# Will this change to a Trainium2 kernel pass its check?

The kernel runs 3 model parts in a row (tinyllama, hgrn, minicpm2) on the 8 cores of one Trainium2 chip. It is written with Tile and Bass and kept as a source tree under src/, which a build step joins into one file. The check builds it, runs it in the instruction-level simulator with the race detector on, and compares the outputs with a reference. The source before the change passes.

## The change

~~~diff
--- a/src/common/arena.py
+++ b/src/common/arena.py
@@ -1,6 +1,6 @@
 from dataclasses import dataclass
 from concourse import mybir
-from src.common.chunks import COUNT
+from src.common.chunks import COUNT, HALF, HALVES
 from src.common.epochs import INDEX
 ALIGN = 64
 LIMIT = 212_736
@@ -23,6 +23,9 @@
         return INDEX[self.born] <= INDEX[other.dies] and INDEX[other.born] <= INDEX[self.dies]
 def each(name, shape, dtype, born, dies):
     return [Buf(f"{name}{c}", shape, dtype, born, dies) for c in range(COUNT)]
+def split_col(name, born, dies):
+    out = each(name, (HALF, HALVES), mybir.dt.float32, born, dies)
+    return out + [Buf(f"{name}{c}_split", (HALF, 2, HALVES), mybir.dt.bfloat16, born, dies) for c in range(COUNT)]
 def fit(order):
     at, top, placed = {}, 0, []
     for b in order:
--- a/src/common/boxes.py
+++ b/src/common/boxes.py
@@ -4,7 +4,7 @@
 HID_TILES = 8
 PLAN = [
     *[Buf(f"box{c}{i}", (P, CORES * 2 * WIDTH), BF16, "start", "end") for c in range(COUNT) for i in range(2)],
-    *[Buf(f"row_box{c}{i}", (CORES, WIDTH), F32, "start", "end") for c in range(COUNT) for i in range(2)],
+    *[Buf(f"row_box{c}{i}", (CORES, 2, WIDTH), BF16, "start", "end") for c in range(COUNT) for i in range(2)],
     Buf("hid_box", (P, CORES * HID_TILES * WIDTH), BF16, "start", "end"),
 ]
 class Boxes:
--- a/src/common/consts.py
+++ b/src/common/consts.py
@@ -4,12 +4,10 @@
 MASKED = -1.0e30
 PLAN = [
     Buf("ident", (P, P), BF16, "start", "end"),
-    Buf("ident_f32", (P, P), F32, "start", "end"),
     Buf("mask", (P, P), BF16, "start", "t_attend"),
     Buf("turn", (P, P), BF16, "start", "m_attend"),
     Buf("ones_col", (P, 1), BF16, "start", "end"),
     Buf("minus_half", (P, 1), F32, "start", "end"),
-    Buf("ones_rows", (8, P), F32, "start", "end"),
     Buf("vec_rows", (P, P), BF16, "start", "t_mix"),
     Buf("vecs", (P, P), F32, "start", "end"),
 ]
@@ -17,16 +15,13 @@
     def __init__(self, kit):
         nc = kit.nc
         self.ident, self.mask, self.turn = kit.take("ident"), kit.take("mask"), kit.take("turn")
-        self.ones_col, self.ones_rows = kit.take("ones_col"), kit.take("ones_rows")
+        self.ones_col = kit.take("ones_col")
         self.minus_half = kit.take("minus_half")
-        nc.vector.memset(self.ones_rows[:], 1.0)
         nc.vector.memset(self.minus_half[:], -0.5)
         nc.gpsimd.memset(self.ident[:], 0.0)
         nc.gpsimd.affine_select(out=self.ident[:], in_=self.ident[:], compare_op=ALU.not_equal, fill=1.0, base=0, pattern=[[-1, P]], channel_multiplier=1)
         nc.gpsimd.memset(self.mask[:], 0.0)
         nc.gpsimd.affine_select(out=self.mask[:], in_=self.mask[:], compare_op=ALU.is_ge, fill=MASKED, base=0, pattern=[[-1, P]], channel_multiplier=1)
-        self.ident_f32 = kit.take("ident_f32")
-        nc.vector.tensor_copy(self.ident_f32[:], self.ident[:])
         nc.vector.memset(self.ones_col[:], 1.0)
         for half in (0, 64):
             lo, hi = slice(half, half + 32), slice(half + 32, half + 64)
--- a/src/common/exchange.py
+++ b/src/common/exchange.py
@@ -4,7 +4,7 @@
 MOVES = 48
 SPREAD = "R p j t -> S p R j t"
 DEAL = "R p S j t -> S p R j t"
-ROWS = "R p t -> S (R p) t"
+ROWS = "R p d t -> S (R p) d t"
 class Line:
     def __init__(self, tc, boxes):
         self.tc = tc
--- a/src/common/norms.py
+++ b/src/common/norms.py
@@ -12,29 +12,38 @@
     nc = kit.nc
     nc.vector.tensor_scalar(out, sums, scale, EPS, ALU.mult, ALU.add)
     nc.gpsimd.tensor_tensor(out, out, kit.consts.minus_half[0 : out.shape[0]].to_broadcast(list(out.shape)), ALU.pow)
+def split(kit, value, out):
+    kit.nc.vector.tensor_copy(out[:, 0], value)
+    kit.nc.vector.tensor_sub(out[:, 1], value, out[:, 0])
 def square_sums(kit, squares, row):
     nc = kit.nc
     ps = kit.bank("tr", [1, row.shape[-1]])
     for i, sq in enumerate(squares):
         nc.tensor.matmul(ps[:], kit.consts.ones_col[0 : sq.shape[0], :], sq, start=i == 0, stop=i == len(squares) - 1)
-    nc.vector.tensor_copy(row, ps[:])
+    split(kit, ps[:], row)
 class Factors:
-    def __init__(self, kit, sums, col, out, width):
-        self.kit, self.part_sums, self.col, self.out, self.width = kit, sums, col, out, width
+    def __init__(self, kit, sums, name, out, width):
+        self.kit, self.part_sums, self.out, self.width = kit, sums, out, width
+        self.col, self.halves = kit.take(name), kit.take(f"{name}_split")
     def sums(self):
         kit, (n, parts) = self.kit, self.col.shape
         ps = kit.bank("tr", [n, parts])
+        senders = self.part_sums.shape[0]
         for i in range(parts):
-            lhsT = self.part_sums[:, i * n : (i + 1) * n]
-            kit.nc.tensor.matmul(ps[:, i : i + 1], lhsT, kit.consts.ones_rows[0 : lhsT.shape[0], 0:1], start=True, stop=True)
-        finish(kit, self.col, ps[:], 1.0 / self.width)
+            for half in range(2):
+                lhsT = self.part_sums[:, half, i * n : (i + 1) * n]
+                kit.nc.tensor.matmul(ps[:, i : i + 1], lhsT, kit.consts.ones_col[0:senders, :], start=half == 0, stop=half == 1)
+        finish(kit, self.col[:], ps[:], 1.0 / self.width)
+        split(kit, self.col[:], self.halves)
     def spread(self):
-        spread(self.kit, self.col, self.out)
-def spread(kit, col, out):
+        spread(self.kit, self.halves, self.out[:])
+def spread(kit, halves, out):
     nc = kit.nc
-    n, parts = col.shape
+    n, _, parts = halves.shape
     ps = kit.bank("tr", [P, parts * n])
     for i in range(parts):
-        nc.tensor.matmul(ps[:, i * n : (i + 1) * n], col[:, i : i + 1].to_broadcast([n, P]), kit.consts.ident_f32[0:n, 0:n], start=True, stop=True)
+        for half in range(2):
+            lhsT = halves[:, half, i : i + 1].to_broadcast([n, P])
+            nc.tensor.matmul(ps[:, i * n : (i + 1) * n], lhsT, kit.consts.ident[0:n, 0:n], start=half == 0, stop=half == 1)
     nc.scalar.copy(out, ps[:])
 
--- a/src/hgrn/ffn.py
+++ b/src/hgrn/ffn.py
@@ -13,7 +13,7 @@
 def gate_up(kit, c):
     gx_all, ss_all = kit.kept["h_feed"][c]
     rstd, hid = kit.take(f"h_rstd{c}"), kit.take(f"h_hid{c}")
-    factors = norms.Factors(kit, ss_all[0:OWNERS, :], kit.take(f"h_rstd_col{c}"), rstd, D)
+    factors = norms.Factors(kit, ss_all[0:OWNERS], f"h_rstd_col{c}", rstd, D)
     feed = [(k, gx_all[:, k // 2, k % 2, :]) for k in range(KT)]
     return glu.GateUp(kit, feed, kit.kept["h_w_gu"], HID_TILES, factors, hid, box(kit, c))
 def box(kit, c):
--- a/src/hgrn/plan.py
+++ b/src/hgrn/plan.py
@@ -1,5 +1,5 @@
 from src.common import weights
-from src.common.arena import Buf, each
+from src.common.arena import Buf, each, split_col
 from src.common.chunks import HALF, HALVES, WIDTH
 from src.common.types import BF16, CORES, F32, P
 from src.hgrn.config import CH, CT, D, HID, HID_TILES, KT, OWN, PAD
@@ -12,8 +12,8 @@
     *weights.bufs("h_w_down", CORES * len(HID_TILES), OWN, 1, "t_wave3", "h_close"),
     Buf("h_half_bias", (CT, 2), F32, "start", "h_mix"),
     *each("h_sq0", (P, 2, WIDTH), BF16, "t_wave0", "h_mix"),
-    *each("h_ss0", (1, WIDTH), F32, "t_wave0", "h_mix"),
-    *each("h_rstd0_col", (HALF, HALVES), F32, "h_project", "h_mix"),
+    *each("h_ss0", (1, 2, WIDTH), BF16, "t_wave0", "h_mix"),
+    *split_col("h_rstd0_col", "h_project", "h_mix"),
     *each("h_rstd0", (P, WIDTH), F32, "h_project", "h_mix"),
     *[Buf(f"h_{name}{m}", (CT, 3 if name == "pre" else 1, WIDTH), F32, "h_project", "h_mix") for m in range(2) for name in SCRATCH],
     *[b for m in range(2) for b in each(f"h_trail{m}_", (CT, 1, WIDTH), F32, "h_project", "h_mix")],
@@ -21,8 +21,8 @@
     *each("h_x1", (P, 2, WIDTH), F32, "h_mix", "h_close"),
     *each("h_sq", (P, 2, WIDTH), BF16, "h_mix", "h_ffn"),
     *each("h_gx", (P, 2, WIDTH), BF16, "h_mix", "h_ffn1"),
-    *each("h_ss", (1, WIDTH), F32, "h_mix", "h_ffn1"),
-    *each("h_rstd_col", (HALF, HALVES), F32, "h_ffn", "h_ffn1"),
+    *each("h_ss", (1, 2, WIDTH), BF16, "h_mix", "h_ffn1"),
+    *split_col("h_rstd_col", "h_ffn", "h_ffn1"),
     *each("h_rstd", (P, WIDTH), F32, "h_ffn", "h_ffn1"),
     *each("h_hid", (P, len(HID_TILES), WIDTH), BF16, "h_ffn", "h_close"),
     *each("h_y", (P, 2, WIDTH), BF16, "h_ffn", "m_close"),
--- a/src/hgrn/project.py
+++ b/src/hgrn/project.py
@@ -15,7 +15,7 @@
 def steps(kit, c):
     gy_all, ss_all = kit.kept["h_in"][c]
     rstd, mixT = kit.take(f"h_rstd0{c}"), kit.take(f"h_mixT{c}")
-    factors = norms.Factors(kit, ss_all[0:OWNERS, :], kit.take(f"h_rstd0_col{c}"), rstd, D)
+    factors = norms.Factors(kit, ss_all[0:OWNERS], f"h_rstd0_col{c}", rstd, D)
     kit.kept.setdefault("h_mixT", []).append(mixT)
     banks = {}
     out = []
--- a/src/minicpm2/ffn.py
+++ b/src/minicpm2/ffn.py
@@ -26,13 +26,15 @@
     sums = kit.bank("acc", [B, 1])
     accumulate(nc, sums[:], [(sq[:, k, :], kit.consts.ones_col[:]) for k in range(KT)])
     norms.finish(kit, col[:], sums[:], 1.0 / D)
+    halves = kit.take("m_rstd2_split")
+    norms.split(kit, col[:], halves)
     both, act, hid = kit.take("m_both"), kit.take("m_act"), kit.take("m_hid")
     pair = [kit.bank("acc", [P, HID_TILES, B]) for _ in range(2)]
     for ps, w in zip(pair, (gate, up)):
         for i, lo in enumerate(STARTS):
             accumulate(nc, ps[:, i, :], [(w.at(k, lo, P), gx[:, k, :]) for k in range(KT)])
         if w is gate:
-            norms.spread(kit, col[:], rstd[:])
+            norms.spread(kit, halves, rstd[:])
     for half, ps in enumerate(pair):
         nc.vector.tensor_mul(both[:, half], ps[:], rstd[:].unsqueeze(1).to_broadcast([P, HID_TILES, B]))
     nc.scalar.activation(act[:], both[:, 0], ACT.Silu)
--- a/src/minicpm2/plan.py
+++ b/src/minicpm2/plan.py
@@ -21,6 +21,7 @@
     Buf("m_sq", (P, KT, B), BF16, "m_qkv", "m_ffn"),
     Buf("m_xg", (P, KT, B), BF16, "m_qkv", "m_qkv"),
     Buf("m_rstd_col", (B, 1), F32, "m_qkv", "m_qkv"),
+    Buf("m_rstd_split", (B, 2, 1), BF16, "m_qkv", "m_qkv"),
     Buf("m_rstd", (P, B), F32, "m_qkv", "m_qkv"),
     Buf("m_raw", (P, G + 1, B), BF16, "m_qkv", "m_qkv"),
     Buf("m_v_new", (B, 2, E), BF16, "m_qkv", "m_attend"),
@@ -37,6 +38,7 @@
     Buf("m_gx", (P, KT, B), BF16, "m_ffn", "m_ffn"),
     Buf("m_sq2", (P, KT, B), BF16, "m_ffn", "m_ffn"),
     Buf("m_rstd2", (B, 1), F32, "m_ffn", "m_ffn"),
+    Buf("m_rstd2_split", (B, 2, 1), BF16, "m_ffn", "m_ffn"),
     Buf("m_rstd_t", (P, B), F32, "m_ffn", "m_ffn"),
     Buf("m_both", (P, 2, HID_TILES, B), F32, "m_ffn", "m_ffn"),
     Buf("m_act", (P, HID_TILES, B), F32, "m_ffn", "m_ffn"),
--- a/src/minicpm2/qkv.py
+++ b/src/minicpm2/qkv.py
@@ -35,10 +35,12 @@
     sums = kit.bank("tr", [B, 1])
     first = accumulate(nc, sums[:], [(sq[:, k, :], kit.consts.ones_col[:]) for k in range(KT)])
     norms.finish(kit, col[:], sums[:], 1.0 / D)
+    halves = kit.take("m_rstd_split")
+    norms.split(kit, col[:], halves)
     ps = kit.bank("acc", [P, G + 1, B])
     for g in range(G + 1):
         accumulate(nc, ps[:, g, :], [(w[:, k, g * P : (g + 1) * P], xg[:, k, :]) for k in range(KT)])
-    norms.spread(kit, col[:], rstd[:])
+    norms.spread(kit, halves, rstd[:])
     raw, turned = kit.take("m_raw"), kit.bank("acc", [P, G + 1, B])
     nc.vector.tensor_mul(raw[:], ps[:], rstd[:].unsqueeze(1).to_broadcast([P, G + 1, B]))
     nc.tensor.matmul(turned[:], rot[:], raw[:], start=True, stop=True)
--- a/src/tinyllama/embed.py
+++ b/src/tinyllama/embed.py
@@ -28,7 +28,9 @@
     kit.kept["t_hT"], kit.kept["t_fac"] = hT, fac
 def spread_factors(kit):
     fac, plain, scaled = kit.kept["t_fac"], kit.take("t_rstd_k"), kit.take("t_rstd_q")
-    norms.spread(kit, fac[:], plain[:])
+    halves = kit.take("t_fac_split")
+    norms.split(kit, fac[:], halves)
+    norms.spread(kit, halves, plain[:])
     kit.nc.scalar.mul(scaled[:], plain[:], SCALE)
     kit.kept["t_spread"] = (plain, scaled)
 
--- a/src/tinyllama/ffn.py
+++ b/src/tinyllama/ffn.py
@@ -16,7 +16,7 @@
 def gate_up(kit, c):
     gx_all, ss_all = kit.kept["t_feed"][c]
     rstd, hid = kit.take(f"t_rstd{c}"), kit.take(f"t_hid{c}")
-    factors = norms.Factors(kit, ss_all, kit.take(f"t_rstd_col{c}"), rstd, D)
+    factors = norms.Factors(kit, ss_all, f"t_rstd_col{c}", rstd, D)
     feed = [(2 * r + j, gx_all[:, r, j, :]) for r in range(CORES) for j in range(2)]
     kit.kept.setdefault("t_hid", []).append(hid)
     return glu.GateUp(kit, feed, kit.kept["t_w_gu"], HID_TILES, factors, hid)
--- a/src/tinyllama/plan.py
+++ b/src/tinyllama/plan.py
@@ -1,5 +1,5 @@
 from src.common import weights
-from src.common.arena import Buf, each
+from src.common.arena import Buf, each, split_col
 from src.common.chunks import HALF, HALVES, TOKENS, WIDTH
 from src.common.types import BF16, F32, P
 from src.tinyllama.config import D, E, GU_PARTS, HEADS, HID, HID_TILES, KT, OWN, TILES
@@ -10,6 +10,7 @@
     Buf("t_gain_raw", (P, KT), BF16, "start", "start"),
     Buf("t_gain", (P, KT), F32, "start", "start"),
     Buf("t_fac", (P, TILES), F32, "start", "t_qkv"),
+    Buf("t_fac_split", (P, 2, TILES), BF16, "t_qkv", "t_qkv"),
     Buf("t_hT", (P, KT, TOKENS), BF16, "start", "t_qkv"),
     Buf("t_w_q", (P, KT, HEADS * E), BF16, "start", "t_qkv"),
     *[Buf(f"t_w_{name}", (P, KT, E), BF16, "start", "t_qkv") for name in "kv"],
@@ -31,8 +32,8 @@
     *each("t_x1", (P, 2, WIDTH), F32, "t_mix", "h_project"),
     Buf("t_sq", (P, 2, WIDTH), BF16, "t_mix", "t_mix"),
     *each("t_gx", (P, 2, WIDTH), BF16, "t_mix", "t_ffn"),
-    *each("t_ss", (1, WIDTH), F32, "t_mix", "t_ffn"),
-    *each("t_rstd_col", (HALF, HALVES), F32, "t_ffn", "t_wave3"),
+    *each("t_ss", (1, 2, WIDTH), BF16, "t_mix", "t_ffn"),
+    *split_col("t_rstd_col", "t_ffn", "t_wave3"),
     *each("t_rstd", (P, WIDTH), F32, "t_ffn", "t_wave3"),
     *[b for name in ("gate", "up") for b in weights.bufs(f"t_w_{name}", KT, HID, GU_PARTS, "start", [f"t_wave{i}" for i in range(GU_PARTS)])],
     *weights.bufs("t_w_down", len(HID_TILES), D, len(HID_TILES), "start", "h_project"),
~~~

## Review

Nothing has been printed yet beyond the change itself, which turns float32 row sums into split bfloat16 pairs. This read asks how the arena places a buffer, what limits it enforces, and how lifetimes decide sharing.

~~~text
$ cat -n src/common/arena.py | sed -n '1,66p'
1	from dataclasses import dataclass
2	from concourse import mybir
3	from src.common.chunks import COUNT
4	from src.common.epochs import INDEX
5	ALIGN = 64
6	LIMIT = 212_736
7	SMALL = 1024
8	SEED = 7
9	@dataclass(frozen=True)
10	class Buf:
11	    name: str
12	    shape: tuple
13	    dtype: object
14	    born: str
15	    dies: str
16	    @property
17	    def bytes(self):
18	        n = mybir.dt.size(self.dtype)
19	        for extent in self.shape[1:]:
20	            n *= extent
21	        return -(-n // ALIGN) * ALIGN
22	    def meets(self, other):
23	        return INDEX[self.born] <= INDEX[other.dies] and INDEX[other.born] <= INDEX[self.dies]
24	def each(name, shape, dtype, born, dies):
25	    return [Buf(f"{name}{c}", shape, dtype, born, dies) for c in range(COUNT)]
26	def fit(order):
27	    at, top, placed = {}, 0, []
28	    for b in order:
29	        spot = 0
30	        for lo, hi in sorted((at[p.name], at[p.name] + p.bytes) for p in placed if p.meets(b)):
31	            if spot + b.bytes <= lo:
32	                break
33	            spot = max(spot, hi)
34	        at[b.name] = spot
35	        top = max(top, spot + b.bytes)
36	        placed.append(b)
37	    return at, top
38	def pack(bufs, rounds=600):
39	    order = sorted(bufs, key=lambda b: (b.bytes < SMALL, INDEX[b.born] - INDEX[b.dies], -b.bytes))
40	    large = sum(b.bytes >= SMALL for b in bufs)
41	    at, top = fit(order)
42	    seed = SEED
43	    for _ in range(rounds):
44	        if top <= LIMIT:
45	            break
46	        seed = (seed * 1103515245 + 12345) % 2**31
47	        i, j = seed // 7 % large, seed // 7919 % large
48	        trial = list(order)
49	        trial.insert(j, trial.pop(i))
50	        found = fit(trial)
51	        if found[1] <= top:
52	            order, (at, top) = trial, found
53	    assert top <= LIMIT, f"the plan needs {top} bytes a partition"
54	    return at
55	class Arena:
56	    def __init__(self, pool, bufs):
57	        self.pool, self.bufs, self.at = pool, {b.name: b for b in bufs}, pack(bufs)
58	        assert len(self.bufs) == len(bufs), "two buffers of one name"
59	    def take(self, name):
60	        b = self.bufs.pop(name)
61	        return self.pool.tile(list(b.shape), b.dtype, name=name, offset=self.at[name])
62	    def again(self, name):
63	        b = self.bufs[name]
64	        return self.pool.tile(list(b.shape), b.dtype, name=name, offset=self.at[name])
65	    def take_chunks(self, name, count):
66	        return [self.take(f"{name}{i}") for i in range(count)]
~~~

The change rewrites Factors and spread in norms.py and adds split. This read asks which engines and banks the old row sums, column sums and spread used.

~~~text
$ cat -n src/common/norms.py | sed -n '1,39p'
1	from src.common.types import ACT, ALU, P
2	EPS = 1e-6
3	def token_factors(kit, x, junks, out, width):
4	    nc = kit.nc
5	    for j, tile in enumerate(x):
6	        if j % 2 == 0:
7	            nc.scalar.activation(junks[0], tile[:], ACT.Square, accum_out=out[:, j : j + 1])
8	        else:
9	            nc.vector.scalar_tensor_tensor(junks[1], tile[:], 1.0, tile[:], ALU.mult, ALU.mult, accum_out=out[:, j : j + 1])
10	    finish(kit, out, out, 1.0 / width)
11	def finish(kit, out, sums, scale):
12	    nc = kit.nc
13	    nc.vector.tensor_scalar(out, sums, scale, EPS, ALU.mult, ALU.add)
14	    nc.gpsimd.tensor_tensor(out, out, kit.consts.minus_half[0 : out.shape[0]].to_broadcast(list(out.shape)), ALU.pow)
15	def square_sums(kit, squares, row):
16	    nc = kit.nc
17	    ps = kit.bank("tr", [1, row.shape[-1]])
18	    for i, sq in enumerate(squares):
19	        nc.tensor.matmul(ps[:], kit.consts.ones_col[0 : sq.shape[0], :], sq, start=i == 0, stop=i == len(squares) - 1)
20	    nc.vector.tensor_copy(row, ps[:])
21	class Factors:
22	    def __init__(self, kit, sums, col, out, width):
23	        self.kit, self.part_sums, self.col, self.out, self.width = kit, sums, col, out, width
24	    def sums(self):
25	        kit, (n, parts) = self.kit, self.col.shape
26	        ps = kit.bank("tr", [n, parts])
27	        for i in range(parts):
28	            lhsT = self.part_sums[:, i * n : (i + 1) * n]
29	            kit.nc.tensor.matmul(ps[:, i : i + 1], lhsT, kit.consts.ones_rows[0 : lhsT.shape[0], 0:1], start=True, stop=True)
30	        finish(kit, self.col, ps[:], 1.0 / self.width)
31	    def spread(self):
32	        spread(self.kit, self.col, self.out)
33	def spread(kit, col, out):
34	    nc = kit.nc
35	    n, parts = col.shape
36	    ps = kit.bank("tr", [P, parts * n])
37	    for i in range(parts):
38	        nc.tensor.matmul(ps[:, i * n : (i + 1) * n], col[:, i : i + 1].to_broadcast([n, P]), kit.consts.ident_f32[0:n, 0:n], start=True, stop=True)
39	    nc.scalar.copy(out, ps[:])
~~~

The change reshapes row_box in boxes.py. This read asks how the boxes are handed out and in what shapes.

~~~text
$ cat -n src/common/boxes.py | sed -n '1,37p'
1	from src.common.arena import Buf
2	from src.common.chunks import COUNT, HALF, WIDTH
3	from src.common.types import BF16, CORES, F32, P
4	HID_TILES = 8
5	PLAN = [
6	    *[Buf(f"box{c}{i}", (P, CORES * 2 * WIDTH), BF16, "start", "end") for c in range(COUNT) for i in range(2)],
7	    *[Buf(f"row_box{c}{i}", (CORES, WIDTH), F32, "start", "end") for c in range(COUNT) for i in range(2)],
8	    Buf("hid_box", (P, CORES * HID_TILES * WIDTH), BF16, "start", "end"),
9	]
10	class Boxes:
11	    def __init__(self, arena):
12	        self.wide = [[arena.take(f"box{c}{i}") for i in range(2)] for c in range(COUNT)]
13	        self.rows = [[arena.take(f"row_box{c}{i}") for i in range(2)] for c in range(COUNT)]
14	        self.hid = arena.take("hid_box")
15	        self.turn, self.row_turn = [0] * COUNT, [0] * COUNT
16	    def all(self):
17	        pairs = [box for kind in (self.wide, self.rows) for pair in kind for box in pair]
18	        return [box[:] for box in (*pairs, self.hid)]
19	    def next(self, c, width=WIDTH, parts=2):
20	        box = self.wide[c][self.turn[c] % 2]
21	        self.turn[c] += 1
22	        return box[:, 0 : CORES * parts * width].rearrange("p (r j t) -> p r j t", r=CORES, j=parts)
23	    def next_row(self, c):
24	        box = self.rows[c][self.row_turn[c] % 2]
25	        self.row_turn[c] += 1
26	        return box[:]
27	    def outputs(self):
28	        n = CORES * 2 * P
29	        flat = [box[0:HALF, 0:n] for box in self.wide[0]]
30	        flat += [self.hid[0:HALF, i * n : (i + 1) * n] for i in range(CORES * HID_TILES * WIDTH // n)]
31	        return [x.rearrange("p (r f) -> p r f", r=CORES) for x in flat]
32	    def spare(self, c):
33	        n = CORES * 2 * WIDTH
34	        return self.hid[:, c * n : (c + 1) * n].rearrange("p (r j t) -> p r j t", r=CORES, j=2)
35	    def hidden(self, first, tiles):
36	        lo, n = first * CORES * WIDTH, tiles * CORES * WIDTH
37	        return self.hid[:, lo : lo + n].rearrange("p (r i t) -> p r i t", r=CORES, i=tiles)
~~~

The change alters the ROWS pattern in exchange.py. This read asks how the exchange rearranges source and destination and what it moves.

~~~text
$ cat -n src/common/exchange.py | sed -n '1,23p'
1	from src.common.stream import SYNC
2	from src.common.types import CORES
3	CHIP = [list(range(CORES))]
4	MOVES = 48
5	SPREAD = "R p j t -> S p R j t"
6	DEAL = "R p S j t -> S p R j t"
7	ROWS = "R p t -> S (R p) t"
8	class Line:
9	    def __init__(self, tc, boxes):
10	        self.tc = tc
11	        with tc.collective(replica_groups=CHIP, shared_outs=boxes, sems=MOVES, stream="line") as self.cc:
12	            self.cc.wait_entry_barrier(synchronizes=boxes)
13	            self.free = list(self.cc.sems)
14	    def gather(self, dst, src, pattern=SPREAD, after=None):
15	        self._move(dst, src, after, repeat=pattern)
16	    def scatter(self, dst, src, pattern=DEAL):
17	        self._move(dst, src, None, rearrange=pattern)
18	    def _move(self, dst, src, after, **form):
19	        sem = self.free.pop(0)
20	        inc = self.cc.remote_dma_broadcast_einops(dst, src, remote_sem=sem, **form)
21	        if after is not None:
22	            self.tc.add_manual_dep(self.cc.last_trigger.ins, after.ins.name, SYNC, reason="leave the DMA engines to the others")
23	        self.cc.wait_inc(sem, inc, acquire=[dst])
~~~

The four files showed how arena.py packs, that boxes.py hands row boxes out by turn, that exchange.py gathers them, and that norms.py holds the sums. This grep asks for each use in src of these helpers, sums and removed constants.

~~~text
$ grep -rnE 'square_sums|next_row|ident_f32|ones_rows|Factors|factors|norms\.|_ss|ROWS|spread_factors|rstd|t_fac|row_box' src
src/minicpm2/plan.py:23:    Buf("m_rstd_col", (B, 1), F32, "m_qkv", "m_qkv"),
src/minicpm2/plan.py:24:    Buf("m_rstd", (P, B), F32, "m_qkv", "m_qkv"),
src/minicpm2/plan.py:39:    Buf("m_rstd2", (B, 1), F32, "m_ffn", "m_ffn"),
src/minicpm2/plan.py:40:    Buf("m_rstd_t", (P, B), F32, "m_ffn", "m_ffn"),
src/minicpm2/ffn.py:23:    gx, sq, col, rstd = kit.take("m_gx"), kit.take("m_sq2"), kit.take("m_rstd2"), kit.take("m_rstd_t")
src/minicpm2/ffn.py:28:    norms.finish(kit, col[:], sums[:], 1.0 / D)
src/minicpm2/ffn.py:35:            norms.spread(kit, col[:], rstd[:])
src/minicpm2/ffn.py:37:        nc.vector.tensor_mul(both[:, half], ps[:], rstd[:].unsqueeze(1).to_broadcast([P, HID_TILES, B]))
src/minicpm2/qkv.py:32:    sq, xg, rstd, col = (kit.take(f"m_{name}") for name in ("sq", "xg", "rstd", "rstd_col"))
src/minicpm2/qkv.py:37:    norms.finish(kit, col[:], sums[:], 1.0 / D)
src/minicpm2/qkv.py:41:    norms.spread(kit, col[:], rstd[:])
src/minicpm2/qkv.py:43:    nc.vector.tensor_mul(raw[:], ps[:], rstd[:].unsqueeze(1).to_broadcast([P, G + 1, B]))
src/common/kit.py:20:    kept: dict = field(default_factory=dict)
src/common/consts.py:7:    Buf("ident_f32", (P, P), F32, "start", "end"),
src/common/consts.py:12:    Buf("ones_rows", (8, P), F32, "start", "end"),
src/common/consts.py:20:        self.ones_col, self.ones_rows = kit.take("ones_col"), kit.take("ones_rows")
src/common/consts.py:22:        nc.vector.memset(self.ones_rows[:], 1.0)
src/common/consts.py:28:        self.ident_f32 = kit.take("ident_f32")
src/common/consts.py:29:        nc.vector.tensor_copy(self.ident_f32[:], self.ident[:])
src/common/rope.py:14:def turn(kit, ps, raw, tmp, cos, sin, out, factors):
src/common/rope.py:16:    nc.vector.tensor_mul(raw, ps, factors)
src/common/boxes.py:7:    *[Buf(f"row_box{c}{i}", (CORES, WIDTH), F32, "start", "end") for c in range(COUNT) for i in range(2)],
src/common/boxes.py:13:        self.rows = [[arena.take(f"row_box{c}{i}") for i in range(2)] for c in range(COUNT)]
src/common/boxes.py:23:    def next_row(self, c):
src/common/exchange.py:7:ROWS = "R p t -> S (R p) t"
src/common/glu.py:5:    def __init__(self, kit, feed, weights, tiles, factors, hid, box=None):
src/common/glu.py:6:        self.kit, self.feed, self.weights, self.tiles, self.factors, self.hid = kit, feed, weights, tiles, factors, hid
src/common/glu.py:16:            self.factors.sums()
src/common/glu.py:23:            self.factors.spread()
src/common/glu.py:35:            self.factors.sums()
src/common/glu.py:40:            self.factors.spread()
src/common/glu.py:46:        nc.vector.tensor_mul(both[:], ps[:], self.factors.out[:].unsqueeze(1).to_broadcast([P, 2, t]))
src/common/norms.py:3:def token_factors(kit, x, junks, out, width):
src/common/norms.py:15:def square_sums(kit, squares, row):
src/common/norms.py:21:class Factors:
src/common/norms.py:29:            kit.nc.tensor.matmul(ps[:, i : i + 1], lhsT, kit.consts.ones_rows[0 : lhsT.shape[0], 0:1], start=True, stop=True)
src/common/norms.py:38:        nc.tensor.matmul(ps[:, i * n : (i + 1) * n], col[:, i : i + 1].to_broadcast([n, P]), kit.consts.ident_f32[0:n, 0:n], start=True, stop=True)
src/tinyllama/plan.py:12:    Buf("t_fac", (P, TILES), F32, "start", "t_qkv"),
src/tinyllama/plan.py:20:    *[Buf(f"t_rstd_{name}", (P, TOKENS), F32, "t_qkv", "t_qkv") for name in "kq"],
src/tinyllama/plan.py:34:    *each("t_ss", (1, WIDTH), F32, "t_mix", "t_ffn"),
(87 lines in all)
~~~

boxes.py imports its sizes from chunks.py and types.py, and arena.py imports COUNT from chunks.py. This grep of constant definitions asks what WIDTH, HALF, HALVES and COUNT are.

~~~text
$ grep -rnE '^(COUNT|HALF|HALVES|WIDTH|TOKENS|P|CORES|INDEX|EPOCHS|[A-Z_]+, ?[A-Z_, ]+|[A-Z_0-9]+) *=' src
src/minicpm2/config.py:2:B = 24
src/minicpm2/config.py:3:PAIRS = 12
src/minicpm2/config.py:4:D = 1536
src/minicpm2/config.py:5:KT = 12
src/minicpm2/config.py:6:G = 3
src/minicpm2/config.py:7:E = 64
src/minicpm2/config.py:8:PAST = 640
src/minicpm2/config.py:9:POS_TILES = 5
src/minicpm2/config.py:10:HEADS = B * G
src/minicpm2/config.py:11:HID = 480
src/minicpm2/config.py:12:HID_TILES = 4
src/minicpm2/config.py:13:SCALE = 0.125
src/minicpm2/config.py:14:DEPTH = 0.194
src/minicpm2/config.py:15:OWNERS = 6
src/minicpm2/config.py:16:SHARDS = {
src/minicpm2/plan.py:5:ROW = PAST + 1
src/minicpm2/plan.py:6:QKV = G * 2 * E + 2 * E + E
src/minicpm2/plan.py:7:PLAN = [
src/minicpm2/ffn.py:7:STARTS = [*range(0, (HID_TILES - 1) * P, P), HID - P]
src/minicpm2/ffn.py:8:SKIP = (HID_TILES - 1) * P - STARTS[-1]
src/minicpm2/cache.py:4:LOADS = 4
src/minicpm2/qkv.py:8:Q, K = G * 2 * E, 2 * E
src/common/outputs.py:4:PLAN = [
src/common/arena.py:5:ALIGN = 64
src/common/arena.py:6:LIMIT = 212_736
src/common/arena.py:7:SMALL = 1024
src/common/arena.py:8:SEED = 7
src/common/banks.py:2:BANK_BYTES = 2048
src/common/banks.py:3:RINGS = {"acc": (0, 1, 2, 3, 4, 5), "wide": (0, 2, 4), "tr": (6, 7)}
src/common/stream.py:3:RING = 24
src/common/stream.py:4:SYNC = mybir.DependencyInfo(mybir.DependencyClass.Sync, mybir.DependencyReason.DATA)
src/common/epochs.py:1:ORDER = (
src/common/epochs.py:23:INDEX = {name: i for i, name in enumerate(ORDER)}
src/common/consts.py:4:MASKED = -1.0e30
src/common/consts.py:5:PLAN = [
src/common/chunks.py:1:TOKENS = 384
src/common/chunks.py:2:COUNT = 2
src/common/chunks.py:3:WIDTH = TOKENS // COUNT
src/common/chunks.py:4:HALF = 96
src/common/chunks.py:5:HALVES = WIDTH // HALF
(89 lines in all)
~~~

The chunk constants came out as WIDTH 192, HALF 96 and HALVES 2. The earlier grep placed factors.sums and factors.spread at lines 16 to 40 of glu.py. This read asks in which order glu.py issues them around the wave matmuls and which banks lie between.

~~~text
$ cat -n src/common/glu.py | sed -n '1,60p'
1	from src.common import norms
2	from src.common.matmul import accumulate
3	from src.common.types import ACT, P
4	class GateUp:
5	    def __init__(self, kit, feed, weights, tiles, factors, hid, box=None):
6	        self.kit, self.feed, self.weights, self.tiles, self.factors, self.hid = kit, feed, weights, tiles, factors, hid
7	        self.box = box
8	    def steps(self):
9	        return [lambda i=i: self.tile(i) for i in range(len(self.tiles))]
10	    def wave_steps(self, parts):
11	        return [*[lambda n=n: self.wave(n, parts) for n in range(parts)], self.settle]
12	    def wave(self, n, parts):
13	        nc, t = self.kit.nc, self.hid.shape[-1]
14	        if n == 0:
15	            self.banks = [self.kit.bank("acc", [P, 2, t]) for _ in self.tiles]
16	            self.factors.sums()
17	        lo, hi = len(self.feed) * n // parts, len(self.feed) * (n + 1) // parts
18	        for ps, first in zip(self.banks, self.tiles):
19	            for at, (k, x) in enumerate(self.feed[lo:hi], lo):
20	                for half, w in enumerate(self.weights):
21	                    done = nc.tensor.matmul(ps[:, half, :], w.at(k, first, P), x, start=at == half == 0, stop=at == len(self.feed) - 1, skip_group_check=True)
22	        if n == 0:
23	            self.factors.spread()
24	        return done
25	    def settle(self):
26	        late = None
27	        for i, ps in enumerate(self.banks):
28	            now = self.halves(i, ps)
29	            late and late()
30	            late = now
31	        return late()
32	    def tile(self, i):
33	        nc, lo, t = self.kit.nc, self.tiles[i], self.hid.shape[-1]
34	        if i == 0:
35	            self.factors.sums()
36	        ps = self.kit.bank("acc", [P, 2, t])
37	        for half, w in enumerate(self.weights):
38	            done = accumulate(nc, ps[:, half, :], [(w.at(k, lo, P), x) for k, x in self.feed])
39	        if i == 0:
40	            self.factors.spread()
41	        self.halves(i, ps)()
42	        return done
43	    def halves(self, i, ps):
44	        nc, t = self.kit.nc, self.hid.shape[-1]
45	        both, act = self.kit.glu_work(i)
46	        nc.vector.tensor_mul(both[:], ps[:], self.factors.out[:].unsqueeze(1).to_broadcast([P, 2, t]))
47	        nc.scalar.activation(act[:], both[:, 0, :], ACT.Silu)
48	        def join():
49	            made = nc.vector.tensor_mul(self.hid[:, i, :], act[:], both[:, 1, :])
50	            if self.box is not None and i % 2:
51	                self.kit.line.gather(self.box[:, :, i - 1 : i + 1, :], self.hid[:, i - 1 : i + 1, :])
52	            return made
53	        return join
54	def parts(kit, name, hid, w_down, part):
55	    tiles = range(hid.shape[1])
56	    def group(s):
57	        cols = [(2 * s + j) * P for j in range(2)]
58	        return [(lambda bank, j=j: bank[:, j, :], [(w_down.at(i, col, P), hid[:, i, :]) for i in tiles]) for j, col in enumerate(cols)]
59	    groups = [(group(s), part[:, s]) for s in range(part.shape[1])]
60	    kit.pipeline.run(name, groups, [P, 2, hid.shape[-1]], [hid, *w_down.tiles], kit.boxes.hid)
~~~

The grep of constants named the bank size and the rings at lines 2 and 3 of banks.py and nothing of their rotation. This read asks how kit.bank rotates, since spread and square_sums share the ring named tr.

~~~text
$ cat -n src/common/banks.py | sed -n '1,11p'
1	from concourse import mybir
2	BANK_BYTES = 2048
3	RINGS = {"acc": (0, 1, 2, 3, 4, 5), "wide": (0, 2, 4), "tr": (6, 7)}
4	class Banks:
5	    def __init__(self, pool):
6	        self.pool, self.turn, self.count = pool, dict.fromkeys(RINGS, 0), 0
7	    def take(self, ring, shape, dtype=mybir.dt.float32):
8	        bank = RINGS[ring][self.turn[ring] % len(RINGS[ring])]
9	        self.turn[ring] += 1
10	        self.count += 1
11	        return self.pool.tile(list(shape), dtype, name=f"{ring}{self.count}", offset=bank * BANK_BYTES)
~~~

Factors.sums in norms.py reads the sums and is called from glu.py and project.py, and banks.py alternates banks 6 and 7 for tr. Hazards named: a leftover user of removed constants, row gather shape, matmul accumulation in tr, arena placement. This grep asks whether any removed name survives.

~~~text
$ grep -rnE 'ident_f32|ones_rows|Factors\(|norms\.spread|square_sums\(|\.col\b' src
src/minicpm2/setup.py:11:    nc.vector.tensor_scalar_mul(rot[:], ident[:], kit.vectors.col("m_cos"))
src/minicpm2/setup.py:12:    nc.vector.scalar_tensor_tensor(rot[:], kit.consts.turn[:], kit.vectors.col("m_sin"), rot[:], ALU.mult, ALU.add)
src/minicpm2/ffn.py:35:            norms.spread(kit, col[:], rstd[:])
src/minicpm2/qkv.py:41:    norms.spread(kit, col[:], rstd[:])
src/common/consts.py:7:    Buf("ident_f32", (P, P), F32, "start", "end"),
src/common/consts.py:12:    Buf("ones_rows", (8, P), F32, "start", "end"),
src/common/consts.py:20:        self.ones_col, self.ones_rows = kit.take("ones_col"), kit.take("ones_rows")
src/common/consts.py:22:        nc.vector.memset(self.ones_rows[:], 1.0)
src/common/consts.py:28:        self.ident_f32 = kit.take("ident_f32")
src/common/consts.py:29:        nc.vector.tensor_copy(self.ident_f32[:], self.ident[:])
src/common/norms.py:15:def square_sums(kit, squares, row):
src/common/norms.py:23:        self.kit, self.part_sums, self.col, self.out, self.width = kit, sums, col, out, width
src/common/norms.py:25:        kit, (n, parts) = self.kit, self.col.shape
src/common/norms.py:29:            kit.nc.tensor.matmul(ps[:, i : i + 1], lhsT, kit.consts.ones_rows[0 : lhsT.shape[0], 0:1], start=True, stop=True)
src/common/norms.py:30:        finish(kit, self.col, ps[:], 1.0 / self.width)
src/common/norms.py:32:        spread(self.kit, self.col, self.out)
src/common/norms.py:38:        nc.tensor.matmul(ps[:, i * n : (i + 1) * n], col[:, i : i + 1].to_broadcast([n, P]), kit.consts.ident_f32[0:n, 0:n], start=True, stop=True)
src/tinyllama/ffn.py:19:    factors = norms.Factors(kit, ss_all, kit.take(f"t_rstd_col{c}"), rstd, D)
src/tinyllama/embed.py:31:    norms.spread(kit, fac[:], plain[:])
src/tinyllama/oproj.py:32:        nc.vector.tensor_scalar_mul(gx[:, j, :], ps[:, j, :], kit.vectors.col("t_g_m", j))
src/tinyllama/oproj.py:35:    norms.square_sums(kit, [sq[:, j, :] for j in range(2)], ss[:])
src/hgrn/project.py:18:    factors = norms.Factors(kit, ss_all[0:OWNERS, :], kit.take(f"h_rstd0_col{c}"), rstd, D)
src/hgrn/project.py:45:    nc.vector.scalar_tensor_tensor(feed[:, 0], pre[:, 1, :], kit.vectors.col("h_b_u", m, CT), lose[:, 0], ALU.add, ALU.mult)
src/hgrn/enter.py:18:    norms.square_sums(kit, [sq[:, j, :] for j in range(2)], ss[:])
src/hgrn/ffn.py:16:    factors = norms.Factors(kit, ss_all[0:OWNERS, :], kit.take(f"h_rstd_col{c}"), rstd, D)
src/hgrn/oproj.py:25:        nc.vector.scalar_tensor_tensor(x1[:, j, :], ps[:, j, :], kit.vectors.col("h_b_o", j), y[:, j, :], ALU.add, ALU.add)
src/hgrn/oproj.py:26:        nc.vector.tensor_scalar_mul(gx[:, j, :], x1[:, j, :], kit.vectors.col("h_g_m", j))
src/hgrn/oproj.py:30:    norms.square_sums(kit, [sq[:, j, :] for j in range(2)], ss[:])
~~~

The grep showed no removed name outside consts.py and norms.py, and placed the projection's Factors use at line 18 of project.py. This read asks in what order the sums, projections and spread are issued there and on which banks.

~~~text
$ cat -n src/hgrn/project.py | sed -n '12,50p'
12	    c = kit.vectors.at["h_b_f"]
13	    kit.nc.vector.tensor_scalar(half[:], kit.vectors.cols[0:CT, c : c + 2], SHIFT, 0.5, ALU.add, ALU.mult)
14	    kit.kept["h_half_bias"] = half
15	def steps(kit, c):
16	    gy_all, ss_all = kit.kept["h_in"][c]
17	    rstd, mixT = kit.take(f"h_rstd0{c}"), kit.take(f"h_mixT{c}")
18	    factors = norms.Factors(kit, ss_all[0:OWNERS, :], kit.take(f"h_rstd0_col{c}"), rstd, D)
19	    kit.kept.setdefault("h_mixT", []).append(mixT)
20	    banks = {}
21	    out = []
22	    for m in range(2):
23	        out += [lambda m=m, i=i: group(kit, m, i, gy_all, factors, banks) for i in (2, 1, 0)]
24	        out.append(lambda m=m: scan(kit, c, m, [banks.pop((m, i)) for i in range(3)], rstd, mixT))
25	    return out
26	def group(kit, m, i, gy_all, factors, banks):
27	    w = kit.kept["h_w_yuf"]
28	    if m == 0 and i == 2:
29	        factors.sums()
30	    ps = banks[m, i] = kit.bank("acc", [P, factors.out.shape[-1]])
31	    done = accumulate(kit.nc, ps[:], [(w.at(k, i * CH + m * CT, P), gy_all[:, k // 2, k % 2, :]) for k in range(KT)])
32	    if m == 0 and i == 2:
33	        factors.spread()
34	        kit.kept["h_arrived"] = done
35	def scan(kit, c, m, ps, rstd, mixT):
36	    nc = kit.nc
37	    pre, side, keep, lose, feed = (kit.arena.again(f"h_{name}{m}") for name in ("pre", "side", "keep", "lose", "feed"))
38	    trail = kit.take(f"h_trail{m}_{c}")
39	    for i in range(3):
40	        nc.vector.tensor_mul(pre[:, i, :], ps[i][0:CT], rstd[0:CT])
41	    nc.scalar.activation(side[:, 0], pre[:, 0, :], ACT.Silu)
42	    nc.scalar.activation(keep[:, 0], pre[:, 2, :], ACT.Tanh, bias=kit.kept["h_half_bias"][:, m : m + 1], scale=0.5)
43	    nc.vector.tensor_scalar(lose[:, 0], keep[:, 0], -0.5, 0.5, ALU.mult, ALU.add)
44	    nc.vector.tensor_scalar(keep[:, 0], keep[:, 0], 0.5, 0.5, ALU.mult, ALU.add)
45	    nc.vector.scalar_tensor_tensor(feed[:, 0], pre[:, 1, :], kit.vectors.col("h_b_u", m, CT), lose[:, 0], ALU.add, ALU.mult)
46	    before = kit.kept.get(f"h_state{m}")
47	    start = 0.0 if before is None else before[:, 0, -1:]
48	    nc.vector.tensor_tensor_scan(trail[:, 0], keep[:, 0], feed[:, 0], start, ALU.mult, ALU.add)
49	    kit.kept[f"h_state{m}"] = trail
50	    nc.vector.tensor_mul(mixT[:, m, :], trail[:, 0], side[:, 0])
~~~

Of the hazards named, matmul accumulation in tr is still to be read. This grep of docs asks where the pages speak of start flags in PSUM.

~~~text
$ grep -rnE 'pending.?zero|zero region|accumulation group|einops|512 ?(B|bytes)|same dtype|broadcast.*lhsT|fast weight' docs
(library or docs, not printed)
~~~

The docs grep pointed to lines 105 to 169 of 02-psum.md on start flags, zero regions and the group check. This read asks whether sequential start and stop pairs in one bank keep earlier columns.

~~~text
$ cat -n docs/trainium-docs/memories/02-psum.md | sed -n '105,172p'
(library or docs, not printed)
~~~

By the PSUM page the simulator's group check, for matmuls without skip_group_check=True, lets a single group be open per bank and 32-partition quadrant until its stop, and the loop over halves closes each. The arena peak is not computed and stays open. Does the check on the changed kernel pass?

## Verdict

1. The change stores row sums and norm factors as two bfloat16 parts, value and remainder, and drops ident_f32 and ones_rows. The grep found no user of either outside consts.py and norms.py.
2. Row gather: a row of 192 float32 and one of 2 x 192 bfloat16 both take 768 bytes. boxes.py still alternates the row boxes, and exchange.py line 23 still passes the increment returned by the send to wait_inc, with the destination in acquire. The pattern code was not read, so acceptance of the four-axis pattern is likely.
3. PSUM: halves are the inner loop, so each column group opens with start and closes with stop before the next starts. By 02-psum.md a start=True matmul clears bits and not data, so columns that it does not write still hold their earlier values. The tr ring is taken as often as before.
4. Order: split's subtraction reads the copied half and the value, which is the PSUM row in square_sums and a finished column elsewhere; matmuls read both halves. Tile likely orders these by tile. glu.py and project.py still issue sums before spread, so likely no new cycle appears.
5. Arena: split buffers share their columns' epochs, except t_fac_split, which lives in t_qkv alone while t_fac lives from start to t_qkv. All changed buffers are below SMALL, so large ones keep their sort order. Two 512-byte buffers go and 64-byte ones come. The peak and new neighbours were not computed: open, likely harmless.
6. Precision: two bfloat16 parts likely keep about 16 bits, enough beside bfloat16 data. The arena weighs most; likely outcome: passes.

Forecast: passes.

## The check

~~~text
tile_stack_tinyllama_hgrn_minicpm2.py: 47 modules, 1556 lines
Relative error of output 0 in the simulator: 4.787e-03
Relative error of output 1 in the simulator: 6.377e-03
Relative error of output 2 in the simulator: 6.126e-03
1 passed
~~~

## What the pass rests on

The result settles the verdict: the changed kernel passed, with relative errors of 4.787e-03, 6.377e-03 and 6.126e-03. The order of halves inside each column group appears to matter most. This read asks how the changed norms.py spells the two loops.

~~~text
$ cat -n src/common/norms.py | sed -n '11,49p'
11	def finish(kit, out, sums, scale):
12	    nc = kit.nc
13	    nc.vector.tensor_scalar(out, sums, scale, EPS, ALU.mult, ALU.add)
14	    nc.gpsimd.tensor_tensor(out, out, kit.consts.minus_half[0 : out.shape[0]].to_broadcast(list(out.shape)), ALU.pow)
15	def split(kit, value, out):
16	    kit.nc.vector.tensor_copy(out[:, 0], value)
17	    kit.nc.vector.tensor_sub(out[:, 1], value, out[:, 0])
18	def square_sums(kit, squares, row):
19	    nc = kit.nc
20	    ps = kit.bank("tr", [1, row.shape[-1]])
21	    for i, sq in enumerate(squares):
22	        nc.tensor.matmul(ps[:], kit.consts.ones_col[0 : sq.shape[0], :], sq, start=i == 0, stop=i == len(squares) - 1)
23	    split(kit, ps[:], row)
24	class Factors:
25	    def __init__(self, kit, sums, name, out, width):
26	        self.kit, self.part_sums, self.out, self.width = kit, sums, out, width
27	        self.col, self.halves = kit.take(name), kit.take(f"{name}_split")
28	    def sums(self):
29	        kit, (n, parts) = self.kit, self.col.shape
30	        ps = kit.bank("tr", [n, parts])
31	        senders = self.part_sums.shape[0]
32	        for i in range(parts):
33	            for half in range(2):
34	                lhsT = self.part_sums[:, half, i * n : (i + 1) * n]
35	                kit.nc.tensor.matmul(ps[:, i : i + 1], lhsT, kit.consts.ones_col[0:senders, :], start=half == 0, stop=half == 1)
36	        finish(kit, self.col[:], ps[:], 1.0 / self.width)
37	        split(kit, self.col[:], self.halves)
38	    def spread(self):
39	        spread(self.kit, self.halves, self.out[:])
40	def spread(kit, halves, out):
41	    nc = kit.nc
42	    n, _, parts = halves.shape
43	    ps = kit.bank("tr", [P, parts * n])
44	    for i in range(parts):
45	        for half in range(2):
46	            lhsT = halves[:, half, i : i + 1].to_broadcast([n, P])
47	            nc.tensor.matmul(ps[:, i * n : (i + 1) * n], lhsT, kit.consts.ident[0:n, 0:n], start=half == 0, stop=half == 1)
48	    nc.scalar.copy(out, ps[:])
~~~

The result shows a pass without saying which order carried it. The page 02-psum.md states the group check in words, so this grep of lib asks where the simulator raises on a start inside an open group.

~~~text
$ grep -rnE 'group_check|accumulation group|already open|still open|pending group' lib/concourse
(library or docs, not printed)
~~~

Lines 44 to 47 of norms.py show the column loop outside and the halves loop inside, with start on half 0 and stop on half 1; the lib grep named no raising line. Does the kernel fail once those two loops trade places?

In spread of norms.py the loop over halves stands inside the loop over columns, so the two matmuls of a column group follow each other and the group is stopped before the next group in the same PSUM bank starts. With the loops swapped, the second column's start arrives while the first column's group is open. According to 02-psum.md that start clears the bank's bits on the 32-partition quadrants it writes, here all of them, so the first column would lose its high part, and the simulator's group check should raise on the second start.

~~~diff
--- a/src/common/norms.py
+++ b/src/common/norms.py
@@ -41,8 +41,8 @@
     nc = kit.nc
     n, _, parts = halves.shape
     ps = kit.bank("tr", [P, parts * n])
-    for i in range(parts):
-        for half in range(2):
+    for half in range(2):
+        for i in range(parts):
             lhsT = halves[:, half, i : i + 1].to_broadcast([n, P])
             nc.tensor.matmul(ps[:, i * n : (i + 1) * n], lhsT, kit.consts.ident[0:n, 0:n], start=half == 0, stop=half == 1)
     nc.scalar.copy(out, ps[:])
~~~

The build likely succeeds, and the simulator should then stop in the first tinyllama spread, with three columns, on a group check error: a matmul with start=True while another accumulation group is open in that bank.

~~~text
tile_stack_tinyllama_hgrn_minicpm2.py: 47 modules, 1556 lines
E   concourse.bass_interp.WorkerFailure: Worker process crashed during simulation: 1 (exit code 1), 2 (exit code 1), 3 (exit code 1), 4 (exit code 1), 5 (exit code 1), 6 (exit code 1), 7 (exit code 1), 8 (exit code 1)
E   Worker 1 raised RuntimeError: I-306: start=True matmul into tr10_304 clears the has_written bits of its PSUM bank on partitions 0-127 while an accumulation group is still open there (no stop=True yet): that group's next start=False matmul would overwrite its partial sums instead of accumulating
E   caused by RuntimeError: in instruction I-306: OpDebugInfo(OpDebugInfoData { op_name: None, tensorizer_id: None, filename: Some("tile_stack_tinyllama_hgrn_minicpm2.py"), lineno: Some(491), bass_funcname: Some("common_norms__spread"), kernel_name: Some("test_tile_stack_tinyllama_hgrn_minicpm2:timed_kernel"), 
E   (The other workers' errors are in this exception's `raised`, and on stderr.)
1 failed
~~~

## Why

In src/common/norms.py, spread now adds two bfloat16 matmuls, value and remainder, into each column group of one tr tile in PSUM. The halves loop is the inner one, so stop on half 1 closes a column's group before the next column's start. With the two loops swapped, worker 1 raised in common_norms__spread: a start=True matmul into tr10_304 while an accumulation group was still open there. That run bears out the loop order in spread alone; the runs do not isolate the row gather, the arena placement, the same loop order in Factors.sums or the accuracy of the split. In spread, the source before the change and the version that passed closed each column's group before starting the next, while the version that failed issued a start=True matmul with a group still open.

Read before the verdict: src/common/arena.py:1-66, src/common/norms.py:1-39, src/common/boxes.py:1-37, src/common/exchange.py:1-23, src/common/glu.py:1-60, src/common/banks.py:1-11, src/hgrn/project.py:12-50, docs/trainium-docs/memories/02-psum.md:105-172.
